# Will this change to a Trainium2 kernel pass its check?

The kernel runs 4 model parts in a row (lintf, samvit, mingru, tinystar) on the 8 cores of one Trainium2 chip. It is written with Tile and Bass and kept as a source tree under src/, which a build step joins into one file. The check builds it, runs it in the instruction-level simulator with the race detector on, and compares the outputs with a reference. The source before the change passes.

## The change

~~~diff
--- a/src/common/gelu.py
+++ b/src/common/gelu.py
@@ -1,19 +1,26 @@
 from src.common.isa import FN
 PER_BANK = 4
+def up(p, bank, tiles, rows, xT, w, units, ready):
+    deep = xT.shape[1]
+    for n, j in enumerate(tiles):
+        for k in range(deep):
+            lane = p.pe.after(ready, bank.free)
+            last = n == len(tiles) - 1 and k == deep - 1
+            m = (lane if last else lane.quiet).matmul(bank.ap[:, n * rows : (n + 1) * rows], w[:, k, units[j]], xT[:, k, :], start=k == 0, stop=k == deep - 1)
+    return m
+def gelu(p, hid, bank, tiles, cols, bias, m):
+    rows, marks = hid.shape[2], []
+    for n, j in enumerate(tiles):
+        marks.append(p.act.after(m).activation(hid[:, j, :], bank.ap[:, n * rows : (n + 1) * rows], FN.Gelu_apprx_tanh, bias=cols[:, bias + j : bias + j + 1]))
+    bank.free = marks[-1]
+    return marks
 def up_gelu(p, hid, xT, w, cols, bias, ring, ready, landed, per_bank=PER_BANK, units=None):
-    tiles, rows, deep = hid.shape[1], hid.shape[2], xT.shape[1]
+    tiles = hid.shape[1]
     units = units or [slice(j * 128, j * 128 + 128) for j in range(tiles)]
     marks = []
     for g in range(0, tiles, per_bank):
-        bank = p.bank[ring[(g // per_bank) % len(ring)]]
-        mine = range(g, min(g + per_bank, tiles))
-        for j in mine:
-            for k in range(deep):
-                lane = p.pe.after(ready, landed[g // per_bank], bank.free)
-                last = j == mine[-1] and k == deep - 1
-                m = (lane if last else lane.quiet).matmul(bank.ap[:, (j - g) * rows : (j - g + 1) * rows], w[:, k, units[j]], xT[:, k, :], start=k == 0, stop=k == deep - 1)
-        for j in mine:
-            marks.append(p.act.after(m).activation(hid[:, j, :], bank.ap[:, (j - g) * rows : (j - g + 1) * rows], FN.Gelu_apprx_tanh, bias=cols[:, bias + j : bias + j + 1]))
-        bank.free = marks[-1]
+        bank, mine = p.bank[ring[(g // per_bank) % len(ring)]], range(g, min(g + per_bank, tiles))
+        m = up(p, bank, mine, hid.shape[2], xT, w, units, [ready, landed[g // per_bank]])
+        marks += gelu(p, hid, bank, mine, cols, bias, m)
     return marks
 
--- a/src/lintf/mlp.py
+++ b/src/lintf/mlp.py
@@ -1,6 +1,6 @@
 from concourse import bass
 from src.common import exchange
-from src.common.gelu import up_gelu
+from src.common.gelu import gelu, up, up_gelu
 from src.common.isa import ALU, FN
 from src.common.mm import bias_row, chain
 from src.common.norm import centred, statistics
@@ -9,7 +9,7 @@
 from src.common.warm import pace, spin
 from src.lintf import config as C
 from src.lintf.mix import ALL, RESIDUAL
-PARTS = (4, 3)
+PARTS = (4, 1)
 def norm(p, x1, gap):
     t, cols, bank = p.t, p.t("l.cols"), p.bank[RESIDUAL]
     root = statistics(p, bank.ap, [ALL], t("stat"), t("mean"), t("root")[:, 0:1], C.EPS, x1)
@@ -29,13 +29,29 @@
         p.bank[b].free = m
         marks.append(m)
     return marks
-def product(p, slot, there):
-    t, part = p.t, p.bank[PARTS[slot]]
+def rows_of(p, slot):
+    return p.t("l.h2s")[:, slot, :].rearrange("p (k r) -> p k r", k=4)
+def product(p, there):
+    t, part = p.t, p.bank[PARTS[0]]
     landed = [p.stream.mark("l.up")] * 2
-    xT = t("l.h2s")[:, slot, :].rearrange("p (k r) -> p k r", k=4)
-    hid = up_gelu(p, t("l.hid")[:, slot, :, :], xT, t("l.up"), t("l.cols"), C.BIAS_UP, (0, 1), there, landed, units=hidden(8))
-    steps = [(t("l.hid")[:, slot, j, :], t("l.down")[:, j, :], hid[j], p.stream.mark(f"l.down{j // 4}")) for j in range(8)]
+    hid = up_gelu(p, t("l.hid"), rows_of(p, 0), t("l.up"), t("l.cols"), C.BIAS_UP, (0, 1), there, landed, units=hidden(8))
+    steps = [(t("l.hid")[:, j, :], t("l.down")[:, j, :], hid[j], p.stream.mark(f"l.down{j // 4}")) for j in range(8)]
     return chain(p, part.ap, steps, part.free)
+class Rest:
+    def __init__(self, p, there):
+        self.p, self.there, self.ups, self.hid = p, there, [], []
+    def up(self, half, bank):
+        p = self.p
+        tiles = range(4 * half, 4 * half + 4)
+        m = up(p, p.bank[bank], tiles, 128, rows_of(p, 1), p.t("l.up"), hidden(8), [self.there, p.stream.mark("l.up")])
+        self.ups.append((bank, tiles, m))
+    def gelu(self):
+        for bank, tiles, m in self.ups:
+            self.hid += gelu(self.p, self.p.t("l.rest"), self.p.bank[bank], tiles, self.p.t("l.cols"), C.BIAS_UP, m)
+    def down(self, half):
+        p, part = self.p, self.p.bank[PARTS[1]]
+        steps = [(p.t("l.rest")[:, j, :], p.t("l.down")[:, j, :], self.hid[j], p.stream.mark(f"l.down{half}")) for j in range(4 * half, 4 * half + 4)]
+        return chain(p, part.ap, steps, None if half else part.free, part="next" if half else "first")
 def stage(p, x1, gap, behind):
     t, bank = p.t, p.bank[RESIDUAL]
     spin(p, 2, 2)
@@ -47,14 +63,13 @@
     behind()
     spin(p, 2, 2)
     pace(p, 2, 3, t("l.xn"), h2)
-    return [product(p, slot, there[slot]) for slot in range(2)]
-def send(p, slot, side, part):
+    return product(p, there[0]), Rest(p, there[1])
+def share(p, slot, side, part):
     t, bank = p.t, p.bank[PARTS[slot]]
     own = 1 - side if slot == 0 else side
     residual = t("l.x1z")[:, bass.ds(own, 1), :].rearrange("p a n -> p (a n)")
     bank.free = p.dve.after(part, p.residual, p.empty).tensor_tensor(t("l.q")[:, slot, :], bank.ap, residual, ALU.add)
-    (sent,) = exchange.swap(p, (f"q{slot}", t("l.qfar")[:, slot, :], t("l.q")[:, slot, :], bank.free))
-    return sent, [sent.there, bank.free]
+    return f"q{slot}", t("l.qfar")[:, slot, :], t("l.q")[:, slot, :], bank.free
 def output(p, slot, ready):
     t, s = p.t, slice(slot, slot + 1)
     return p.dve.after(ready).tensor_tensor(t("l.y")[:, s, :], t("l.q")[:, s, :], t("l.qfar")[:, s, :], ALU.add)
--- a/src/lintf/plan.py
+++ b/src/lintf/plan.py
@@ -6,14 +6,17 @@
         ("l.wide_a", (2, 512), BF16),
         ("l.wide_m", (2, 512), BF16),
         ("l.bup", (128, 8), BF16),
-        ("l.cols", (128, 24), F32),
         ("l.rows", (5, 512), BF16),
     ]),
-    *pack("w1", 0, (A, M), [
+    *pack("const", 4480, (A, SAMVIT), [("l.cols", (128, 24), F32)]),
+    *pack("w1", 0, (A, A), [
         ("l.wk", (128, 4, 512), BF16),
         ("l.wv", (128, 4, 512), BF16),
         ("l.wq", (128, 4, 512), BF16),
         ("l.wo", (128, 4, 512), BF16),
+    ]),
+    *pack("w1", 14336, (M, SAMVIT), [("l.rest", (128, 8, 128), BF16)]),
+    *pack("w1", 16384, (A, SAMVIT), [
         ("l.up", (128, 4, 1024), BF16),
         ("l.down", (128, 8, 512), BF16),
     ]),
@@ -21,7 +24,7 @@
         ("l.q", (128, 2, 512), BF16),
         ("l.y", (128, 2, 512), BF16),
     ]),
-    *pack("w1", 36864, (A, M), [("l.x1z", (128, 2, 512), F32)]),
+    *pack("w1", 36864, (A, SAMVIT), [("l.x1z", (128, 2, 512), F32)]),
     *pack("act", 0, (A, M), [
         ("l.x", (128, 512), BF16),
         ("l.xn", (128, 512), BF16),
@@ -37,7 +40,7 @@
         ("l.mix", (128, 8, 64), BF16),
         ("l.mT", (128, 4, 128), BF16),
         ("l.h2T", (128, 4, 128), BF16),
-        ("l.hid", (128, 2, 8, 128), BF16),
+        ("l.hid", (128, 8, 128), BF16),
     ]),
 ]
 
--- a/src/mingru/mlp.py
+++ b/src/mingru/mlp.py
@@ -14,19 +14,20 @@
     t, bank = p.t, p.bank[RESIDUAL]
     steps = [(k, *step) for k in range(4) for step in ((t("m.y1")[:, tile(k)], t("m.order")), bias_col(p, t("m.rows"), 0, tile(k), C.ROWS))]
     return onto_tiles(p, rows_of(p, 0), steps, [y1, bank.free])
-def stage(p, trail):
+def stage(p, trail, other):
     t, rows, bank = p.t, C.ROWS, p.bank[RESIDUAL]
     x1, h2T = rows_of(p, 0), t("m.h2")[:, 0, :]
     steps = [(r, t("m.gT")[:, r, :]) for r in range(8)]
     m = turned_product(p, bank, t("m.wo"), steps, rows, 4, [trail.there, p.stream.mark("m.wo")], onto=True, pitch=C.BOTH)
     sq = p.act.after(m).activation(t("m.sq"), x1, FN.Square)
-    spin(p, 1, 2)
+    spin(p, 5, 2)
     gain = t("m.cols")[:, C.GAIN_M : C.GAIN_M + 4]
     h2 = rms_norm(p, h2T.rearrange("p (k r) -> p k r", k=4), x1, t("m.sq"), gain, (t("m.xg"), t("m.root")), C.EPS, p.bank[0], sq)
     p.act.engine.preload_act_table(FN.Silu)
     (far,) = exchange.swap(p, ("m_h2", t("m.h2")[:, 1, :], h2T, h2))
     p.stream.through("t.wq1", after=far.here)
-    spin(p, 1, 3)
+    send = other()
+    spin(p, 5, 3)
     hid, both = [], t("m.h2").rearrange("p s (k r) -> p s k r", k=4)
     for c, (gb, ub) in enumerate(RING):
         for b, w in ((gb, t("m.gate")), (ub, t("m.up"))):
@@ -40,12 +41,12 @@
     steps = [(j, t("m.hid")[:, j, :], hid[j // HALF], p.stream.mark("m.down")) for j in range(2 * HALF)]
     m = turned_product(p, bank, t("m.down"), steps, C.BOTH, 4, onto=True)
     share = p.dve.after(m).tensor_copy(t("m.pT"), rows_of(p, 1))
-    (swapped,) = exchange.swap(p, ("m_p", t("m.far"), t("m.pT").rearrange("p k r -> p (k r)"), share))
+    swapped, later = exchange.swap(p, ("m_p", t("m.far"), t("m.pT").rearrange("p k r -> p (k r)"), share), send)
     p.stream.through("t.down", after=swapped.here)
     other = t("m.far").rearrange("p (k r) -> p k r", k=4)
     parts = [p.dve.after(swapped.there, share).tensor_tensor(t("m.yT")[:, :, s], x1[:, :, s], other[:, :, s], ALU.add) for s in (slice(0, C.CRIT), slice(C.CRIT, rows))]
     bank.free = parts[1]
-    return parts[0]
+    return parts[0], [later.there, send[-1]]
 def output(p):
     t, bank = p.t, p.bank[1]
     m = rows_again(p, bank, t("m.yT"), p.bank[RESIDUAL].free)
--- a/src/mingru/plan.py
+++ b/src/mingru/plan.py
@@ -19,8 +19,8 @@
     *pack("w1", 0, ("m_scan", M), [
         ("m.gate", (128, 4, 768), BF16),
         ("m.up", (128, 4, 768), BF16),
-        ("m.down", (128, 6, 512), BF16),
     ]),
+    *pack("w2", 14336, ("m_scan", M), [("m.down", (128, 6, 512), BF16)]),
     *pack("act", 0, (A, T), [("m.y1", (64, 768), BF16)]),
     *pack("act", 2048, (A, M), [
         ("m.xq", (128, 4, 40), BF16),
--- a/src/samvit/attend.py
+++ b/src/samvit/attend.py
@@ -54,8 +54,6 @@
     v = p.dve.after(v).tensor_copy(t("s.v"), vb.ap[:, 0:384].rearrange("p (h f) -> p h f", h=6))
     vb.free = v
     return [q, k], v
-def stage(p, rows, gap):
-    hT = norm(p, rows)
-    gap()
-    return project(p, hT)
+def stage(p, rows):
+    return project(p, norm(p, rows))
 
--- a/src/samvit/mlp.py
+++ b/src/samvit/mlp.py
@@ -21,14 +21,14 @@
     t = p.t
     other = t("s.other").rearrange("p (k r) -> p k r", k=3)
     return [chain(p, out, [(other[:, k, :], t("s.far")[:, k, C.COLS[c]]) for k in range(3)], [heads.there, p.stream.mark("s.far")], part="next") for c, out in enumerate(halves(p, RESIDUAL))]
-def norm(p, x1):
+def norm(p, x1, rest):
     t, cols = p.t, p.t("s.cols")
     row = p.pairs[RESIDUAL][:, :, :].rearrange("p a f -> p (a f)")[:, 0:768]
     root, shift, negated = (t("root")[:, i : i + 1] for i in range(3))
     m = statistics(p, row, C.COLS, t("stat"), t("mean"), root, C.EPS, x1, negated)
     xn = centred_halves(p, t("s.xn"), p.pairs[RESIDUAL][:, :, :], t("mean"), root, negated, shift, m)
-    spin(p, 4, 2, after=p.steps[0])
-    spin(p, 4, 2, after=p.steps[1])
+    rest.up(0, 7)
+    spin(p, 4, 1, after=p.steps[1])
     turned = turn(p, t("s.xn"), (6, 0), (SIX[4:6], SIX[0:4]), xn)
     marks = []
     for lane, bank, m0, tiles in ((p.dve, 0, turned[1], range(0, 4)), (p.act, 6, turned[0], range(4, 6))):
@@ -37,19 +37,19 @@
                        C.column(cols, C.TILES_M, k, C.GAIN_M), C.column(cols, C.TILES_M, k, C.BIAS_M), m0)
         p.bank[bank].free = m
         marks.append(m)
-    spin(p, 4, 4, after=turned[1])
+    rest.up(1, 5)
     xh = p.act.after(xn).activation(t("s.xh"), row, FN.Copy, scale=0.5)
     p.act.engine.preload_act_table(FN.Gelu_apprx_tanh)
     p.bank[2 * RESIDUAL].free = p.bank[2 * RESIDUAL + 1].free = xh
     return marks, xh
-def stage(p, heads, gap):
+def stage(p, heads, rest):
     t = p.t
     p.stream.unpark("m.vec", "t.vec")
     x1 = projected(p, heads)
-    spin(p, 4, 3)
-    h2, xh = norm(p, x1)
-    gap()
+    spin(p, 4, 2)
+    h2, xh = norm(p, x1, rest)
     hid = up_gelu(p, t("s.hid"), t("s.h2T"), t("s.up"), t("s.cols"), C.BIAS_UP, (0, 1, 6, 7), h2, [p.stream.mark("s.up0", "s.up1", "s.up2")] * 3, units=hidden(12))
+    rest.gelu()
     roots(p)
     sent = []
     for c, out in enumerate(halves(p, PARTIAL)):
--- a/src/schedule.py
+++ b/src/schedule.py
@@ -53,21 +53,18 @@
             s_attend.empty(p)
             p.stream.unpark("s.vec", "s.rows")
             p.stream.through("l.down1", after=states.here)
-            parts = l_mlp.stage(p, l_mix.stage(p, k, states), lambda: s_attend.ahead(p), lambda: s_attend.prepare(p))
+            part, rest = l_mlp.stage(p, l_mix.stage(p, k, states), lambda: s_attend.ahead(p), lambda: s_attend.prepare(p))
             norm.roots(p)
-            rows, ready = l_mlp.send(p, 0, side, parts[0])
+            send = l_mlp.share(p, 0, side, part)
+            (rows,) = exchange.swap(p, send)
             p.stream.through("s.up2", after=rows.here)
-            late = lambda: rest.append(l_mlp.send(p, 1, side, parts[1])[1])
-            rest = []
-            qk, v = s_attend.stage(p, l_mlp.output(p, 0, ready), late)
+            qk, v = s_attend.stage(p, l_mlp.output(p, 0, [rows.there, send[-1]]))
             folds = m_windows.prepare(p)
             mT = s_scores.stage(p, qk, v)
             (heads,) = exchange.swap(p, ("heads", t("s.other"), t("s.mT").rearrange("p j r -> p (j r)"), mT))
             p.stream.through("t.kn1", after=heads.here)
             s_mlp.early(p, mT)
-            own = lambda rank: t("l.y")[:, 1 - rank // 4, :]
-            other_work = lambda: exchange.to_first(p, "y0", [(slots.by_rank(p.gathered["y0"]), own)], l_mlp.output(p, 1, rest))
-            halves, tails = s_mlp.stage(p, heads, other_work)
+            halves, tails = s_mlp.stage(p, heads, rest)
             p.stream.through("m.wo", after=halves.here)
             ready = m_windows.ahead(p)
             piece = m_windows.stage(p, folds, ready, halves.there)
@@ -77,22 +74,25 @@
             y1 = m_windows.rows(p, tails.there)
             t_query.ahead(p)
             p.dve.after(p.stream.mark("t.vec")).tensor_scalar(t("t.eighth"), t("t.rows")[0:2, :], 0.125, None, ALU.mult)
+            rest.down(0)
             t_keys.turn(p, range(0, 5), (4, 5, 6, 7))
-            warm.spin(p, 1, 2)
             g = m_scan.stage(p, pieces, ready)
             norm.roots(p)
             trail = exchange.scatter(p, "trail", t("m.gT"), t("m.g"), g)
             p.stream.through("m.down", after=trail.here)
             m_mlp.early(p, y1)
+            part = rest.down(1)
             t_keys.turn(p, range(5, 12), (3, 4, 5, 6))
-            warm.spin(p, 1, 1)
-            y2 = m_mlp.stage(p, trail)
+            y2, q1 = m_mlp.stage(p, trail, lambda: l_mlp.share(p, 1, side, part))
             t_query.prepare(p, pieces.here)
             q, k, hT = t_query.stage(p, y2)
             outs = [(slots.by_fours(p.gathered[name]), lambda rank, name=name: t("m." + name)) for name in ("y1", "y2")]
             mT = t_attend.stage(p, q, k, hT, lambda: exchange.to_first(p, "y1y2", outs, [y1, m_mlp.output(p)]))
             h2 = t_mlp.project(p, mT)
+            y0 = l_mlp.output(p, 1, q1)
             h2s = exchange.gather(p, "h2s", t("t.h2s"), t("t.h2T").rearrange("p k r -> p (k r)"), h2)
+            own = lambda rank: t("l.y")[:, 1 - rank // 4, :]
+            exchange.to_first(p, "y0", [(slots.by_rank(p.gathered["y0"]), own)], y0)
             for name in p.gathered:
                 p.foreign.append((h2s.here.sem, h2s.here.count, p.gathered[name]))
             t_mlp.rows(p)
@@ -101,10 +101,10 @@
             shares = exchange.scatter(p, "shares", t("t.shares"), t("t.part"), part, "R p (S c) -> S p R c")
             exchange.gather(p, "all", t("t.all"), t("t.y"), t_total.stage(p, shares))
         with tc.If(core == 0):
-            outputs.copy(p, p.outs[0], p.gathered["y0"], 8)
             outputs.copy(p, p.outs[1], p.gathered["y1"], 4)
             n = 8 * m_config.CRIT
             outputs.copy(p, p.outs[2][m_config.LENGTH - n :, :], p.gathered["y2"][:n, :], 3)
             outputs.copy(p, p.outs[2][: m_config.LENGTH - n, :], p.gathered["y2"][n:, :], 7)
+            outputs.copy(p, p.outs[0], p.gathered["y0"], 8)
         nc.scalar.dma_start(out=p.outs[3], in_=t("t.all").rearrange("p s c -> p (s c)"))
 
~~~

## Review

In the two plan files the diff moves l.cols and m.down, adds l.rest and gives l.up, l.down and l.x1z a longer lifetime, through pack calls with a region name, an offset and a lifetime pair. Which files call or define pack, and which regions, offsets and lifetimes do the other tensors have?

~~~text
$ grep -rnE 'pack\(|SAMVIT|^[A-Z_, ]+ = .*range|"w[0-9]"|"const"' src
src/tinystar/config.py:7:GAIN_A, BIAS_A, GAIN_M, BIAS_M, BIAS_Q, BIAS_O, BIAS_UP = range(0, 42, 6)
src/tinystar/config.py:9:ROW_O, ROW_DOWN, ROW_K, ROW_V = range(4)
src/tinystar/plan.py:5:    *pack("const", 4608, ("s_attend", S), [
src/tinystar/plan.py:11:    *pack("const", 15616, (FIRST, S), [
src/tinystar/plan.py:17:    *pack("w4", 0, (FIRST, A), [
src/tinystar/plan.py:21:    *pack("w4", 18432, ("s_mlp", A), [("t.kT", (128, 12, 3, 128), BF16)]),
src/tinystar/plan.py:22:    *pack("w1", 36864, ("m_scan", A), [
src/tinystar/plan.py:27:    *pack("w2", 20480, ("m_scan", S), [
src/tinystar/plan.py:32:    *pack("act", 2048, (A, S), [
src/tinystar/plan.py:47:    *pack("act", 4096, (A, S), [
src/tinystar/plan.py:54:    *pack("w2", 0, (A, S), [
src/tinystar/plan.py:58:    *pack("w2", 9216, (M, S), [
src/samvit/config.py:3:GAIN_A, BIAS_A, GAIN_M, BIAS_M = range(4)
src/samvit/config.py:6:ROW_O, ROW_DOWN, ROW_V = range(3)
src/samvit/plan.py:5:    *pack("const", 7360, (FIRST, M), [
src/samvit/plan.py:13:    *pack("w2", 0, (FIRST, M), [
src/samvit/plan.py:22:    *pack("w4", 18432, (FIRST, A), [("s.hank", (128, 6, 224), BF16)]),
src/samvit/plan.py:23:    *pack("act", 0, (A, M), [
src/samvit/plan.py:27:    *pack("act", 4096, (A, M), [
src/samvit/plan.py:36:    *pack("act", 11392, (A, A), [
src/samvit/plan.py:40:    *pack("act", 11392, (M, M), [
src/common/isa.py:8:GROUP = [list(range(CORES))]
src/common/slots.py:3:PLAN = pack("recv", 0, ("l_attend", "t_sum"), [
src/common/slots.py:16:]) + pack("const", 5504, ("l_attend", "t_sum"), [("t.all", (96, 8, 96), BF16)])
src/common/arena.py:5:    "const": 19968,
src/common/arena.py:6:    "w1": 49152,
src/common/arena.py:7:    "w2": 61440,
src/common/arena.py:8:    "w3": 11264,
src/common/arena.py:9:    "w4": 27648,
src/common/arena.py:18:def pack(region, start, span, items):
src/common/consts.py:5:PLAN = pack("const", 0, (FIRST, LAST), [
src/common/vectors.py:4:FOUR = [every(4, k) for k in range(4)]
src/common/vectors.py:5:SIX = [every(6, k) for k in range(6)]
src/common/vectors.py:6:JOINED = FOUR + [every(2, k, 512) for k in range(2)]
src/common/vectors.py:7:REPEATED = FOUR + [every(2, k) for k in range(2)]
src/mingru/plan.py:5:    *pack("const", 1024, ("s_attend", M), [
src/mingru/plan.py:13:    *pack("w3", 0, (FIRST, M), [
src/mingru/plan.py:19:    *pack("w1", 0, ("m_scan", M), [
src/mingru/plan.py:24:    *pack("act", 0, (A, T), [("m.y1", (64, 768), BF16)]),
src/mingru/plan.py:25:    *pack("act", 2048, (A, M), [
(50 lines in all)
~~~

The printed list shows pack defined in src/common/arena.py line 18 and src/tinystar/plan.py line 22 placing tensors in w1 from 36864 with first stage m_scan, the offset at which l.x1z now lives until SAMVIT. How does arena.py order its stages, and does it refuse or guard overlapping spans?

~~~text
$ cat -n src/common/arena.py | sed -n '1,70p'
1	from concourse import mybir
2	from src.common.isa import BF16, F32
3	STAGES = ("l_attend", "l_mlp", "s_attend", "s_mlp", "m_scan", "m_gates", "m_mlp", "t_attend", "t_mlp", "t_sum")
4	SIZES = {
5	    "const": 19968,
6	    "w1": 49152,
7	    "w2": 61440,
8	    "w3": 11264,
9	    "w4": 27648,
10	    "recv": 17664,
11	    "act": 22528,
12	}
13	START = {}
14	for _name, _size in SIZES.items():
15	    START[_name] = sum(SIZES[k] for k in START)
16	TOTAL = sum(SIZES.values())
17	WIDTH = {BF16: 2, F32: 4}
18	def pack(region, start, span, items):
19	    out, at = [], start
20	    for name, shape, dtype in items:
21	        free = WIDTH[dtype]
22	        for n in shape[1:]:
23	            free *= n
24	        out.append((name, START[region] + at, free, shape, dtype, (STAGES.index(span[0]), STAGES.index(span[1]))))
25	        at += (free + 31) // 32 * 32
26	    assert at <= SIZES[region], f"{region}: {at} bytes packed, {SIZES[region]} in the region"
27	    return out
28	def check(plan):
29	    assert len({p[0] for p in plan}) == len(plan), "two tensors of one name"
30	    for i, (a, at, n, _, _, span) in enumerate(plan):
31	        for b, bt, m, _, _, other in plan[:i]:
32	            if at < bt + m and bt < at + n and span[0] <= other[1] and other[0] <= span[1]:
33	                raise AssertionError(f"{a} and {b} share bytes in one stage")
34	class Arena:
35	    def __init__(self, tc, plan, stack):
36	        check(plan)
37	        nc = self.nc = tc.nc
38	        base = (nc.sbuf_base + 63) // 64 * 64
39	        pad = base - nc.sbuf_base
40	        stack.enter_context(nc.sbuf_tensor("arena", [128, TOTAL + pad], mybir.dt.uint8))
41	        self.plan = {p[0]: p for p in plan}
42	        self.base, self.placed = base, {}
43	        self.pairs = [stack.enter_context(nc.psum_tensor(f"pair{i}", [128, 2, 512], F32)) for i in range(4)]
44	    def ap(self, name):
45	        if name not in self.placed:
46	            _, at, _, shape, dtype, _ = self.plan[name]
47	            self.placed[name] = self.nc.alloc_sbuf_tensor_at(name, list(shape), dtype, offset=self.base + at)
48	        t = self.placed[name]
49	        return t[tuple(slice(None) for _ in shape_of(t))]
50	def shape_of(t):
51	    return t.shape
~~~

The printed list also shows packs in src/tinystar/plan.py at w1 36864, w2 20480 and w2 0; the one at w1 36864 can meet l.x1z. Which tensors, with which sizes and lifetimes, lie there?

~~~text
$ cat -n src/tinystar/plan.py | sed -n '1,70p'
1	from src.common.arena import pack
2	from src.common.isa import BF16, F32
3	FIRST, A, M, S = "l_attend", "t_attend", "t_mlp", "t_sum"
4	PLAN = [
5	    *pack("const", 4608, ("s_attend", S), [
6	        ("t.cols", (128, 40), F32),
7	        ("t.tall", (39, 128), BF16),
8	        ("t.sel", (12, 96), BF16),
9	        ("t.swap", (128, 128), BF16),
10	    ]),
11	    *pack("const", 15616, (FIRST, S), [
12	        ("t.rows", (4, 768), BF16),
13	        ("t.eighth", (2, 768), BF16),
14	        ("t.pick", (12, 96), F32),
15	        ("t.void", (1, 63), BF16),
16	    ]),
17	    *pack("w4", 0, (FIRST, A), [
18	        ("t.kn", (128, 12, 6, 64), BF16),
19	        ("t.vn", (128, 12, 6, 64), BF16),
20	    ]),
21	    *pack("w4", 18432, ("s_mlp", A), [("t.kT", (128, 12, 3, 128), BF16)]),
22	    *pack("w1", 36864, ("m_scan", A), [
23	        ("t.wq", (128, 6, 768), BF16),
24	        ("t.wk", (128, 6, 2, 64), BF16),
25	        ("t.wv", (128, 6, 64), BF16),
26	    ]),
27	    *pack("w2", 20480, ("m_scan", S), [
28	        ("t.wo", (128, 6, 768), BF16),
29	        ("t.up", (128, 6, 384), BF16),
30	        ("t.down", (128, 3, 768), BF16),
31	    ]),
32	    *pack("act", 2048, (A, S), [
33	        ("t.c", (128, 6, 12), F32),
34	        ("t.sq", (128, 6, 12), BF16),
35	        ("t.cg", (128, 6, 12), F32),
36	        ("t.root", (128, 12), F32),
37	        ("t.hT", (128, 6, 12), BF16),
38	        ("t.xb", (128, 6, 12), BF16),
39	        ("t.qT", (128, 6, 12), BF16),
40	        ("t.vnew", (12, 64), BF16),
41	        ("t.top", (128, 3), F32),
42	        ("t.tot", (128, 3), F32),
43	        ("t.inv", (128, 3), F32),
44	        ("t.mT", (128, 6, 12), BF16),
45	        ("t.h2T", (128, 6, 12), BF16),
46	    ]),
47	    *pack("act", 4096, (A, S), [
48	        ("t.qq", (128, 12, 32), BF16),
49	        ("t.mix", (128, 3, 64), BF16),
50	        ("t.x1", (12, 768), BF16),
51	        ("t.hid", (128, 3, 96), BF16),
52	        ("t.res", (128, 6, 12), F32),
53	    ]),
54	    *pack("w2", 0, (A, S), [
55	        ("t.pr", (128, 3, 2, 384), BF16),
56	        ("t.prT", (128, 3, 6, 128), BF16),
57	    ]),
58	    *pack("w2", 9216, (M, S), [
59	        ("t.part", (96, 768), BF16),
60	        ("t.y", (96, 96), BF16),
61	    ]),
62	]
~~~

arena.py lines 28 to 33 compare byte ranges and declared stage spans, not the real accesses, and src/tinystar/plan.py lines 22 to 23 start t.wq at w1 36864 from m_scan, the offset at which l.x1z starts in the diff. Open hazards: l.x1z against t.wq, l.rest and l.up and l.down against w1, l.cols against const, m.down against w2, swap semaphores, PSUM banks. How does src/lintf/plan.py declare SAMVIT and the rest?

~~~text
$ cat -n src/lintf/plan.py | sed -n '1,45p'
1	from src.common.arena import pack
2	from src.common.isa import BF16, F32
3	A, M, SAMVIT = "l_attend", "l_mlp", "s_mlp"
4	PLAN = [
5	    *pack("const", 1024, (A, M), [
6	        ("l.wide_a", (2, 512), BF16),
7	        ("l.wide_m", (2, 512), BF16),
8	        ("l.bup", (128, 8), BF16),
9	        ("l.cols", (128, 24), F32),
10	        ("l.rows", (5, 512), BF16),
11	    ]),
12	    *pack("w1", 0, (A, M), [
13	        ("l.wk", (128, 4, 512), BF16),
14	        ("l.wv", (128, 4, 512), BF16),
15	        ("l.wq", (128, 4, 512), BF16),
16	        ("l.wo", (128, 4, 512), BF16),
17	        ("l.up", (128, 4, 1024), BF16),
18	        ("l.down", (128, 8, 512), BF16),
19	    ]),
20	    *pack("w1", 32768, (M, SAMVIT), [
21	        ("l.q", (128, 2, 512), BF16),
22	        ("l.y", (128, 2, 512), BF16),
23	    ]),
24	    *pack("w1", 36864, (A, M), [("l.x1z", (128, 2, 512), F32)]),
25	    *pack("act", 0, (A, M), [
26	        ("l.x", (128, 512), BF16),
27	        ("l.xn", (128, 512), BF16),
28	        ("l.hT", (128, 4, 128), BF16),
29	        ("l.low", (128, 512), F32),
30	        ("l.exp", (128, 512), F32),
31	        ("l.k", (128, 512), BF16),
32	        ("l.v", (128, 8, 65), BF16),
33	        ("l.mine", (128, 4, 65), BF16),
34	        ("l.state", (128, 4, 65), BF16),
35	        ("l.qT", (128, 4, 128), BF16),
36	        ("l.den", (128, 2, 4, 1), F32),
37	        ("l.mix", (128, 8, 64), BF16),
38	        ("l.mT", (128, 4, 128), BF16),
39	        ("l.h2T", (128, 4, 128), BF16),
40	        ("l.hid", (128, 2, 8, 128), BF16),
41	    ]),
42	]
~~~

src/lintf/plan.py line 3 sets SAMVIT to s_mlp, so the declared span of l.x1z ends before t.wq begins, although the diff calls share for slot 1 from the m_mlp stage after p.stream.through of t.wq1. When does the stream in src/common/stream.py, the object behind p.stream in the diff, start each load, and what does through with after wait for?

~~~text
$ cat -n src/common/stream.py | sed -n '1,75p'
1	from src.common.isa import F32
2	from src.common.lanes import Mark
3	RING = 32
4	IN_FLIGHT = 4_000_000
5	class Batch:
6	    def __init__(self, name, loads, queue="sync"):
7	        self.name, self.loads, self.queue = name, loads, queue
8	class Stream:
9	    def __init__(self, program):
10	        self.nc = program.nc
11	        self.ring = [program.tc.alloc_semaphore(f"load{i}") for i in range(RING)]
12	        self.order, self.issued, self.parked = [], 0, {}
13	        self.begin()
14	    def begin(self):
15	        self.count, self.live, self.done, self.flying = [0] * RING, {}, [], []
16	    def add(self, batches):
17	        self.order += batches
18	    def through(self, name, after=None):
19	        self.hold(after)
20	        while True:
21	            batch = self.order.pop(0)
22	            self.issue(batch)
23	            if batch.name == name:
24	                return
25	    def park(self, batches):
26	        self.parked |= {b.name: b for b in batches}
27	    def unpark(self, *names):
28	        for name in names:
29	            self.issue(self.parked.pop(name))
30	    def hold(self, mark):
31	        if mark is not None:
32	            self.nc.sync.wait_ge(mark.sem, mark.count)
33	    def issue(self, batch):
34	        self.live[batch.name] = self.load(batch.loads, getattr(self.nc, batch.queue))
35	    def load(self, loads, engine):
36	        slot = self.issued % RING
37	        self.issued += 1
38	        if self.count[slot]:
39	            engine.wait_ge(self.ring[slot], self.count[slot])
40	        self.count[slot] += 16 * len(loads)
41	        mark = Mark(self.ring[slot], self.count[slot])
42	        if engine is self.nc.sync:
43	            self.make_room(sum(size_of(dst) for dst, _ in loads), mark)
44	        for dst, src in loads:
45	            engine.dma_start(out=dst, in_=src).then_inc(self.ring[slot], 16)
46	        self.done += [(mark, dst) for dst, _ in loads]
47	        return mark
48	    def make_room(self, size, mark):
49	        while self.flying and sum(n for n, _ in self.flying) + size > IN_FLIGHT:
50	            _, oldest = self.flying.pop(0)
51	            self.nc.sync.wait_ge(oldest.sem, oldest.count)
52	        self.flying.append((size, mark))
53	    def mark(self, *names):
54	        return [self.live.get(n) for n in names]
55	    def finish(self, done):
56	        for mark, ap in self.done:
57	            t = ap.tensor
58	            done.setdefault((mark.sem, mark.count), []).append(t[tuple(slice(None) for _ in t.shape)])
59	def size_of(ap):
60	    n = 4 if ap.dtype == F32 else 2
61	    for k in ap.shape:
62	        n *= k
63	    return n
~~~

src/common/stream.py lines 18 to 52 make the sync queue wait for the after mark, then issue every batch up to the named one, with waits on older loads (ring slot, bytes in flight); nothing there waits for readers of the old bytes. Which batch contains t.wq, in what order do batches stand, and which lines read or write l.x1z?

~~~text
$ grep -rnE 't\.wq|t\.wk|t\.wv|Batch\(|stream\.(through|add|park|unpark)|l\.x1z|l\.h2s|l\.cols|"m\.down"|order \+=' src
src/tinystar/query.py:31:    p.doubled = p.dve.after(p.stream.mark("t.wk")).tensor_copy(t("t.wk")[:, :, 1, :], t("t.wk")[:, :, 0, :])
src/tinystar/query.py:34:        q = chain(p, qb.ap[:, j * B : j * B + B], cols_by(t("t.hT"), t("t.wq"), tile(j)), [hT, p.stream.mark("t.wq0", "t.wq1"), qb.free])
src/tinystar/query.py:48:    wk = t("t.wk").rearrange("p k a e -> p k (a e)")
src/tinystar/query.py:54:    steps = rows_by(t("t.hT"), t("t.wv"), slice(0, 64)) + [bias_row(p, t("t.rows"), C.ROW_V, slice(0, 64), B)]
src/tinystar/query.py:55:    v = chain(p, vb.ap[:B, 0:64], steps, [hT, vb.free, p.stream.mark("t.wv")])
src/tinystar/plan.py:23:        ("t.wq", (128, 6, 768), BF16),
src/tinystar/plan.py:24:        ("t.wk", (128, 6, 2, 64), BF16),
src/tinystar/plan.py:25:        ("t.wv", (128, 6, 64), BF16),
src/tinystar/loads.py:15:        batches.append(Batch(f"t.{name}n{m}", loads))
src/tinystar/loads.py:26:        return Batch(f"t.{to or name}", pieces(t("t." + name), plain(i(src)), first, last, 2))
src/tinystar/loads.py:30:        Batch("t.vec", tall_loads([i(n) for n in C.TALL], t("t.tall")) + [
src/tinystar/loads.py:39:        Batch("t.pick", [(t("t.pick"), table[bass.ds(core, 1), :, :].rearrange("a i n -> (a i) n"))]),
src/tinystar/loads.py:43:    new = [Batch("t.wk", [(t("t.wk")[:, :, 0, :], plain(i("w_k")))]), Batch("t.wv", [(t("t.wv"), plain(i("w_v")))])]
src/tinystar/loads.py:45:        deep("wo", "w_o", 0, 6), deep("up", "w_up", 0, 6), Batch("t.down", [(t("t.down"), plain(i("w_down")))])]
src/samvit/mlp.py:47:    p.stream.unpark("m.vec", "t.vec")
src/samvit/loads.py:11:    w = lambda name, src: Batch("s." + name, list(zip((t("s." + name)[:, 0:4, :], t("s." + name)[:, 4:6, :]), tiled(i(src), joined=True))))
src/samvit/loads.py:13:        Batch("s.vec", wide_loads([i(n) for n in C.WIDE], t("s.wide")) + tall_loads([i(n) for n in C.TALL], t("s.tall")) + [column_load(i("b_up"), t("s.bup"))]),
src/samvit/loads.py:14:        Batch("s.rows", wide_loads([i(n) for n in C.ROWS], t("s.rows"))),
src/samvit/loads.py:17:        Batch("s.hank", [(t("s.hank")[0:32, :, :], bass.AP(i("pos_bias").tensor, 384, [[1, 32], [1023, 6], [1, 224]]))]),
src/samvit/loads.py:21:        Batch("s.own", pieces(t("s.own"), pick(half), 0, 3)),
src/samvit/loads.py:22:        Batch("s.far", pieces(t("s.far"), pick(1 - half), 0, 3)),
src/samvit/loads.py:23:        *[Batch(f"s.up{c}", pieces(t("s.up"), up, 2 * c, 2 * c + 2)) for c in range(3)],
src/samvit/loads.py:24:        *[Batch(f"s.down{c}", pieces(t("s.down"), down, 4 * c, 4 * c + 4, 2)) for c in range(3)],
src/samvit/attend.py:11:    m = p.pool.memset(p.t("l.x1z")[:, 1, :], 0.0)
src/schedule.py:34:        p.stream.park(small)
src/schedule.py:36:        p.stream.add(batches)
src/schedule.py:41:        p.stream.add(l_loads.batches(p))
src/schedule.py:45:            p.stream.through("l.rows2")
src/schedule.py:54:            p.stream.unpark("s.vec", "s.rows")
src/schedule.py:55:            p.stream.through("l.down1", after=states.here)
src/schedule.py:59:            p.stream.through("s.up2", after=rows.here)
src/schedule.py:66:            p.stream.through("t.kn1", after=heads.here)
src/schedule.py:71:            p.stream.through("m.wo", after=halves.here)
src/schedule.py:76:            p.stream.through("m.up", after=pieces.here)
src/schedule.py:85:            p.stream.through("m.down", after=trail.here)
src/common/slots.py:5:    ("l.h2s", (128, 2, 512), BF16),
src/common/stream.py:17:        self.order += batches
src/mingru/mlp.py:28:    p.stream.through("t.wq1", after=far.here)
src/mingru/mlp.py:40:    steps = [(j, t("m.hid")[:, j, :], hid[j // HALF], p.stream.mark("m.down")) for j in range(2 * HALF)]
src/mingru/mlp.py:41:    m = turned_product(p, bank, t("m.down"), steps, C.BOTH, 4, onto=True)
(65 lines in all)
~~~

The list shows t.wq1 issued at src/mingru/mlp.py line 28 after far.here and t.wq read at src/tinystar/query.py line 34, and src/tinystar/loads.py line 26 builds batches through Batch with pieces. Which batch writes the first pieces of t.wq, and in what order do t.wk, t.wq0, t.wq1 stand relative to m.down and t.wo?

~~~text
$ cat -n src/tinystar/loads.py | sed -n '1,50p'
1	import numpy as np
2	from concourse import bass
3	from src.common.stream import Batch
4	from src.common.vectors import pieces, plain, tall_loads
5	from src.tinystar import config as C
6	def cache(p, core, name, tile):
7	    src = p.ins[f"tinystar_{name}_past"].rearrange("(m s j) o n e -> m s j (o n) e", m=3, s=8)
8	    batches = []
9	    for m in range(3):
10	        mine = src[m, bass.ds(core, 1), :, :, :].rearrange("s j n e -> (s j) n e")
11	        rows, loads = slice(4 * m, 4 * m + 4), []
12	        for part, first, deep in ((tile[0:64, rows, :, :], 0, 6), (tile[64:128, rows, 0:5, :], 384, 5)):
13	            keys = mine[:, first : first + 64 * deep, :].rearrange("j (p t) e -> p j t e", t=deep)
14	            loads.append((part, keys))
15	        batches.append(Batch(f"t.{name}n{m}", loads))
16	    return batches
17	def selection():
18	    out = np.zeros((8, 12, 96), np.float32)
19	    for r in range(8):
20	        for i in range(12):
21	            out[r, i, 32 * (i // 4) + 4 * r + i % 4] = 1
22	    return out
23	def batches(p, core):
24	    i, t = (lambda n: p.ins["tinystar_" + n]), p.t
25	    def deep(name, src, first, last, to=None):
26	        return Batch(f"t.{to or name}", pieces(t("t." + name), plain(i(src)), first, last, 2))
27	    row = lambda n: i(n).rearrange("(a n) -> a n", a=1)
28	    table = p.nc.inline_tensor(selection(), name="row_selection")
29	    small = [
30	        Batch("t.vec", tall_loads([i(n) for n in C.TALL], t("t.tall")) + [
31	            (t("t.rows")[0:1, :], row("b_o")),
32	            (t("t.rows")[1:2, :], row("b_down")),
33	            (t("t.rows")[2:3, 0:64], row("b_k")),
34	            (t("t.rows")[2:3, 64:128], row("b_k")),
35	            (t("t.rows")[3:4, 0:64], row("b_v")),
36	        ], "scalar"),
37	    ]
38	    keys = [
39	        Batch("t.pick", [(t("t.pick"), table[bass.ds(core, 1), :, :].rearrange("a i n -> (a i) n"))]),
40	        *cache(p, core, "k", t("t.kn")),
41	    ]
42	    values = cache(p, core, "v", t("t.vn"))
43	    new = [Batch("t.wk", [(t("t.wk")[:, :, 0, :], plain(i("w_k")))]), Batch("t.wv", [(t("t.wv"), plain(i("w_v")))])]
44	    return small, keys, values, [deep("wq", "w_q", 0, 4, "wq0"), deep("wq", "w_q", 4, 6, "wq1"), *new], [
45	        deep("wo", "w_o", 0, 6), deep("up", "w_up", 0, 6), Batch("t.down", [(t("t.down"), plain(i("w_down")))])]
~~~

src/tinystar/loads.py line 44 puts wq0 (k 0 to 3, 1536 bytes each from 36864, so to 43008) directly before wq1; it covers l.x1z at 36864 to 40960. The slot 1 read of l.x1z now follows line 28 of mlp.py. In what order does src/schedule.py add batches, and does any earlier through or wait change when wq0 is issued?

~~~text
$ cat -n src/schedule.py | sed -n '24,100p'
24	from src.tinystar import mlp as t_mlp
25	from src.tinystar import plan as t_plan
26	from src.tinystar import query as t_query
27	from src.tinystar import total as t_total
28	PLAN = [*consts.PLAN, *slots.PLAN, *l_plan.PLAN, *s_plan.PLAN, *m_plan.PLAN, *t_plan.PLAN]
29	def fill(p, core):
30	    s_small, s_weights = s_loads.batches(p, core)
31	    m_small, gates, m_wo, m_mlp_weights = m_loads.batches(p)
32	    t_small, keys, values, t_first, t_late = t_loads.batches(p, core)
33	    for small in (s_small, m_small, t_small):
34	        p.stream.park(small)
35	    for batches in (s_weights, gates, keys, m_wo, m_mlp_weights, t_first, values, t_late):
36	        p.stream.add(batches)
37	def run(tc, ins, outs):
38	    with ExitStack() as stack, tc.manual_schedule():
39	        p = Program(tc, ins, outs, PLAN, stack)
40	        t, nc = p.t, p.nc
41	        p.stream.add(l_loads.batches(p))
42	        side = nc.vector.snap(nc.vector.partition_id() // 4)
43	        p.gathered = slots.gathered(p)
44	        with p.section("stack"):
45	            p.stream.through("l.rows2")
46	            core = nc.sync.partition_id()
47	            fill(p, core)
48	            norm.roots(p)
49	            consts.make(p)
50	            nc.gpsimd.remote_dma_hostgen_rebase()
51	            k, mine = l_attend.stage(p)
52	            states = exchange.gather(p, "states", t("l.states"), t("l.mine").rearrange("p j f -> p (j f)"), mine)
53	            s_attend.empty(p)
54	            p.stream.unpark("s.vec", "s.rows")
55	            p.stream.through("l.down1", after=states.here)
56	            parts = l_mlp.stage(p, l_mix.stage(p, k, states), lambda: s_attend.ahead(p), lambda: s_attend.prepare(p))
57	            norm.roots(p)
58	            rows, ready = l_mlp.send(p, 0, side, parts[0])
59	            p.stream.through("s.up2", after=rows.here)
60	            late = lambda: rest.append(l_mlp.send(p, 1, side, parts[1])[1])
61	            rest = []
62	            qk, v = s_attend.stage(p, l_mlp.output(p, 0, ready), late)
63	            folds = m_windows.prepare(p)
64	            mT = s_scores.stage(p, qk, v)
65	            (heads,) = exchange.swap(p, ("heads", t("s.other"), t("s.mT").rearrange("p j r -> p (j r)"), mT))
66	            p.stream.through("t.kn1", after=heads.here)
67	            s_mlp.early(p, mT)
68	            own = lambda rank: t("l.y")[:, 1 - rank // 4, :]
69	            other_work = lambda: exchange.to_first(p, "y0", [(slots.by_rank(p.gathered["y0"]), own)], l_mlp.output(p, 1, rest))
70	            halves, tails = s_mlp.stage(p, heads, other_work)
71	            p.stream.through("m.wo", after=halves.here)
72	            ready = m_windows.ahead(p)
73	            piece = m_windows.stage(p, folds, ready, halves.there)
74	            p.act.engine.preload_act_table(FN.Silu)
75	            pieces = exchange.gather(p, "pieces", t("m.pieces"), t("m.piece").rearrange("p k r -> p (k r)"), piece)
76	            p.stream.through("m.up", after=pieces.here)
77	            y1 = m_windows.rows(p, tails.there)
78	            t_query.ahead(p)
79	            p.dve.after(p.stream.mark("t.vec")).tensor_scalar(t("t.eighth"), t("t.rows")[0:2, :], 0.125, None, ALU.mult)
80	            t_keys.turn(p, range(0, 5), (4, 5, 6, 7))
81	            warm.spin(p, 1, 2)
82	            g = m_scan.stage(p, pieces, ready)
83	            norm.roots(p)
84	            trail = exchange.scatter(p, "trail", t("m.gT"), t("m.g"), g)
85	            p.stream.through("m.down", after=trail.here)
86	            m_mlp.early(p, y1)
87	            t_keys.turn(p, range(5, 12), (3, 4, 5, 6))
88	            warm.spin(p, 1, 1)
89	            y2 = m_mlp.stage(p, trail)
90	            t_query.prepare(p, pieces.here)
91	            q, k, hT = t_query.stage(p, y2)
92	            outs = [(slots.by_fours(p.gathered[name]), lambda rank, name=name: t("m." + name)) for name in ("y1", "y2")]
93	            mT = t_attend.stage(p, q, k, hT, lambda: exchange.to_first(p, "y1y2", outs, [y1, m_mlp.output(p)]))
94	            h2 = t_mlp.project(p, mT)
95	            h2s = exchange.gather(p, "h2s", t("t.h2s"), t("t.h2T").rearrange("p k r -> p (k r)"), h2)
96	            for name in p.gathered:
97	                p.foreign.append((h2s.here.sem, h2s.here.count, p.gathered[name]))
98	            t_mlp.rows(p)
99	            warm.spin(p, 6, 2)
100	            part = t_mlp.stage(p, h2s)
~~~

src/schedule.py line 35 puts t_first after m_mlp_weights, so after m.down at line 85 the next batch is wq0, issued at mlp.py line 28; line 38 enters manual_schedule. Does the section code add any wait between readers and loads, through Program, finish or foreign, and how are here marks made?

~~~text
$ grep -rnE 'foreign|finish|manual_schedule|\.here|here=|class (Program|Sent|Lane|Mark)|def (swap|section|after|gather|hold)|tracking|overlap' src/common
src/common/slots.py:18:def gathered(p):
src/common/stream.py:30:    def hold(self, mark):
src/common/stream.py:55:    def finish(self, done):
src/common/lanes.py:2:class Mark:
src/common/lanes.py:10:class Lane:
src/common/lanes.py:17:    def after(self, *marks):
src/common/exchange.py:7:class Sent:
src/common/exchange.py:9:        self.here, self.there = here, there
src/common/exchange.py:13:    p.foreign += [(arrived, n, dst), (sent, m, src)]
src/common/exchange.py:29:def gather(p, name, every, mine, ready):
src/common/exchange.py:33:def swap(p, *sends):
src/common/exchange.py:55:    p.foreign += [(ends[k][0], n, slots[k]) for k in range(2)] + [(sent, 16, mine)]
src/common/exchange.py:74:        p.foreign += [(arrived, len(pieces) * TO_FIRST, gathered), (sent, len(pieces) * 16, mine(0))]
src/common/program.py:8:class Program:
src/common/program.py:25:    def section(self, name):
src/common/program.py:34:            self.foreign = []
src/common/program.py:36:            self.stream.finish(done)
src/common/program.py:37:            for sem, count, ap in self.foreign:
~~~

src/common/program.py calls stream.finish(done) at line 36 and goes through the foreign entries from line 37, and src/common/exchange.py line 9 stores here; those lines do not show whether a wait is added or what here counts. What does here count, which engine sends a swap and in what order do the two sends of the new double swap wait?

~~~text
$ cat -n src/common/exchange.py | sed -n '1,58p'
1	from concourse.libnrt import CoreAddress, get_dma_mask_from_physical, logical_to_physical_core_id
2	from concourse.replica_groups import get_cc_xor_peer_info
3	from src.common.isa import GROUP
4	from src.common.lanes import Mark
5	CORES_PER_NODE = 128
6	TO_FIRST = 4 * 16 + 4 * 8
7	class Sent:
8	    def __init__(self, here, there):
9	        self.here, self.there = here, there
10	def _semaphores(p, name):
11	    return [p.tc.alloc_semaphore(f"{name}_{end}", fresh=True) for end in ("in", "out")]
12	def _track(p, arrived, n, dst, sent, m, src):
13	    p.foreign += [(arrived, n, dst), (sent, m, src)]
14	    return Sent(Mark(sent, m), Mark(arrived, n))
15	def flat(marks):
16	    if isinstance(marks, (list, tuple)):
17	        return [m for part in marks for m in flat(part)]
18	    return [] if marks is None else [marks]
19	def _broadcast(p, name, dst, src, ready, **how):
20	    arrived, sent = _semaphores(p, name)
21	    pool, last = p.nc.gpsimd, flat(ready)
22	    p.pool.after(last[:-1])
23	    if not p.entered:
24	        how["bir_kernel_barrier"], p.entered = GROUP, True
25	    trigger = pool.remote_dma_broadcast_einops(dst, src, remote_sem=arrived, local_sem=sent, **how)
26	    if last:
27	        trigger.wait_op(last[-1].sem, last[-1].count, "sem-ge")
28	    return _track(p, arrived, trigger.ins.remote_sem_inc(), dst, sent, pool.remote_dma_broadcast_local_sem_inc, src)
29	def gather(p, name, every, mine, ready):
30	    return _broadcast(p, name, every, mine, ready, repeat="R p f -> S p R f")
31	def scatter(p, name, out, mine, ready, pattern="R p S f -> S p R f", **sizes):
32	    return _broadcast(p, name, out, mine, ready, rearrange=pattern, sizes=sizes or None)
33	def swap(p, *sends):
34	    ends = [_semaphores(p, name) for name, *_ in sends]
35	    pool = p.nc.gpsimd
36	    for arm in pool.switch_core_id(n=CORES_PER_NODE):
37	        peer = get_cc_xor_peer_info(arm.logical, 4)
38	        for (arrived, sent), (_, theirs, mine, ready) in zip(ends, sends):
39	            for m in flat(ready):
40	                pool.wait_ge(m.sem, m.count)
41	            pool.remote_dma(theirs, mine, remote_sem=arrived, local_sem=sent, pid=peer.peer_pid, routing_id=peer.peer_routing_id, dma_engine_mask=peer.peer_dma_mask)
42	    n = bin(peer.peer_dma_mask).count("1")
43	    return [_track(p, arrived, n, theirs, sent, n, mine) for (arrived, sent), (_, theirs, mine, _) in zip(ends, sends)]
44	def share(p, name, slots, mine, ready):
45	    ends = [_semaphores(p, f"{name}{k}") for k in range(2)]
46	    pool, sent = p.nc.gpsimd, ends[0][1]
47	    for arm in pool.switch_core_id(n=CORES_PER_NODE):
48	        peer, self_ = get_cc_xor_peer_info(arm.logical, 4), CoreAddress.from_physical(logical_to_physical_core_id(arm.logical))
49	        slot = 1 - arm.logical % 8 // 4
50	        for m in flat(ready):
51	            pool.wait_ge(m.sem, m.count)
52	        for pid, rid, mask in ((peer.peer_pid, peer.peer_routing_id, peer.peer_dma_mask), (self_.pnc, self_.rid, 0xFFFF & ~peer.peer_dma_mask)):
53	            pool.remote_dma(slots[slot], mine, remote_sem=ends[slot][0], local_sem=sent, pid=pid, routing_id=rid, dma_engine_mask=mask)
54	    n = bin(peer.peer_dma_mask).count("1")
55	    p.foreign += [(ends[k][0], n, slots[k]) for k in range(2)] + [(sent, 16, mine)]
56	    return [Mark(end[0], n) for end in ends], Mark(sent, 16)
57	def to_first(p, name, pieces, ready):
58	    arrived, sent = _semaphores(p, name)
~~~

src/common/exchange.py lines 12 to 14 and 33 to 43 make here the local sent count of the m_h2 swap, which waits only for h2, so it carries no order from a later share. What does lib/concourse show of how the simulator's race detector judges a DMA write against an engine read?

~~~text
$ grep -rnE '[Rr]ace.?[Dd]etect|happens.before|vector clock|data race|WAR |race condition' lib/concourse
(library or docs, not printed)
~~~

The lines found show sender clocks in lib/concourse/race_detector.pyi and, in lib/concourse/timeline_sim.py, a setting (detect_race_conditions) that runs one detector per core; they do not say which rule it uses, likely clocks. Bank 1 during m_scan stays unchecked. Following src/common/program.py lines 25 to 37: does a section add any wait between a reader of l.x1z and the load of t.wq?

~~~text
$ cat -n src/common/program.py | sed -n '1,60p'
1	from contextlib import contextmanager
2	from src.common.arena import Arena
3	from src.common.lanes import EPOCH, Lane
4	from src.common.stream import Stream
5	class Bank:
6	    def __init__(self, ap):
7	        self.ap, self.free = ap, None
8	class Program:
9	    def __init__(self, tc, ins, outs, plan, stack):
10	        self.tc, self.nc = tc, tc.nc
11	        nc = tc.nc
12	        self.ins = {k: v[tuple(slice(None) for _ in v.shape)] for k, v in ins.items()}
13	        self.outs = [v[:, :] for v in outs]
14	        engines = dict(pe=nc.tensor, act=nc.scalar, dve=nc.vector, pool=nc.gpsimd)
15	        self.lanes = {k: Lane(k, e, tc.alloc_semaphore("lane_" + k)) for k, e in engines.items()}
16	        self.pe, self.act, self.dve, self.pool = (self.lanes[k] for k in engines)
17	        self.arena = Arena(tc, plan, stack)
18	        self.pairs = self.arena.pairs
19	        self.bank = [Bank(self.pairs[i // 2][:, i % 2, :]) for i in range(8)]
20	        self.stream = Stream(self)
21	        self.entered = False
22	    def t(self, name):
23	        return self.arena.ap(name)
24	    @contextmanager
25	    def section(self, name):
26	        done = {}
27	        EPOCH[0] += 1
28	        with self.tc.tile_critical(name=name, done=done):
29	            for lane in self.lanes.values():
30	                lane.begin()
31	            for bank in self.bank:
32	                bank.free = None
33	            self.stream.begin()
34	            self.foreign = []
35	            yield
36	            self.stream.finish(done)
37	            for sem, count, ap in self.foreign:
38	                done.setdefault((sem, count), []).append(whole(ap))
39	            for lane in self.lanes.values():
40	                assert lane.covered, f"{name}: the last instructions of {lane.name} raise nothing"
41	                if lane.count:
42	                    done.setdefault((lane.sem, lane.count), []).extend(whole(a) for a in lane.touched.values())
43	def whole(ap):
44	    t = ap.tensor
45	    return t[tuple(slice(None) for _ in t.shape)]
~~~

The last lines show no wait of a section between the two: src/common/program.py lines 36 to 42 collect completion counts into done. So the slot 1 read of l.x1z and the wq0 load have no edge between them. Bank 1 during m_scan and the y0 order stay open. Does the check on the changed kernel report the l.x1z and t.wq conflict?

## Verdict

1. The change defers the slot 1 half of the lintf MLP. share for slot 1, which reads l.x1z on DVE, moves from the s_attend gap into m_mlp.stage, after p.stream.through("t.wq1", after=far.here).
2. Placement: l.x1z lies at w1 36864 to 40960 (2 x 512 x 4 bytes). t.wq starts at 36864 (src/tinystar/plan.py 22-23); wq0 holds k 0 to 3 (src/tinystar/loads.py 44), 4 x 768 x 2 = 6144 bytes, to 43008, so it covers l.x1z entirely.
3. arena.py 28-33 compares bytes and declared stages, not the real accesses: SAMVIT is s_mlp, t.wq starts at m_scan, so this pair builds although the real read lies in m_mlp.
4. Before, the read was made in s_attend, far ahead of that load. Now stream.py 18-52 makes the sync queue wait for far.here alone, besides ring and in-flight counts of older loads. By exchange.py 33-43 far.here is the local sent count of m_h2, which waits for h2 only. The share is emitted later, and program.py 25-42 shows no wait between the two. Nothing orders the DVE read with the wq0 write; if the read likely comes first in time, values survive but the detector still sees the pair.
5. Closed on bytes: l.cols ends at 4480 + 96 = 4576, below t.cols at 4608; l.rest at 14336 lies above m.up's end at 12288.
6. Open: bank 1 during m_scan, m.down in w2 against samvit readers, y0 delivery order. The certain missing order in step 4 weighs most: data race.

Forecast: data race.

## The check

~~~text
tile_stack_lintf_samvit_mingru_tinystar.py: 46 modules, 1739 lines
E   concourse.bass_interp.WorkerRaceCondition: Worker process crashed during simulation: 1 (exit code 1), 2 (exit code 1), 3 (exit code 1), 4 (exit code 1), 5 (exit code 1), 6 (exit code 1), 7 (exit code 1), 8 (exit code 1)
E   Worker 1 raised bass_rust.RaceCondition: Single-core race (core 0)
E   WRITE(timed_kernel/t.wq_157) without proper synchronization with prior op READ(timed_kernel/l.x1z_278) which is DVE instruction #75, but this WRITE is only synchronized with DVE instructions through #74. The current op is SDMA packets on HWDGE queue of SP (qSPDynamicHW) engines 0,1,2,3,4,5,6,7,8,9,10,11,12,13,14,15 (#70 on engine 0).
E   Prior Instruction I-3167 : DVE TensorTensor out=[dt.bfloat16@timed_kernel/l.q_1194_set+512:[[1024, 128], [1, 512]]] in=[dt.float32@pair0_set+512:[[1024, 128], [1, 512]], dt.float32@timed_kernel/l.x1z_278_set:R[DVE_tmp_6298][[1024, 128], [1, 512]]] op=AluOpType.add  update:S[lane_dve]++1 layer=timed_kernel
E   Current Instruction I-3163 :  SP DMACopy wait:S[load4]>=80 out=[dt.bfloat16@timed_kernel/t.wq_157_set:[[4608, 128], [768, 2], [1, 768]]] in=[dt.bfloat16@tinystar_w_q_set:[[768, 128], [98304, 2], [1, 768]]] queue=qSPDynamicHW mode=Copy oob_is_err=True cce_op=AluOpType.bypass single_packet=False ant_dge_precooked=True  update:S[load8]+=16 layer=timed_kernel
E   Prior READ AP: PhysicalAccessPattern(ap=[[1024, 128], [1, 512]], offset=0, dtype=dt.float32, dynamic_ap_info=None, memref='timed_kernel/l.x1z_278', memsetref='timed_kernel/l.x1z_278_set', shape_register=None, bass_ap=None)
E   Current WRITE AP: PhysicalAccessPattern(ap=[[4608, 128], [768, 2], [1, 768]], offset=0, dtype=dt.bfloat16, dynamic_ap_info=None, memref='timed_kernel/t.wq_157', memsetref='timed_kernel/t.wq_157_set', shape_register=None, bass_ap=None)
E   Shadow view of prior READ:289
E   Shadow view of current WRITE:1043
E   Prior Instruction Traceback:
E     File "test_sim_stack_lintf_samvit_mingru_tinystar.py", line 1161, in test_tile_stack_lintf_samvit_mingru_tinystar
E       _rtest()
E     File "test_sim_stack_lintf_samvit_mingru_tinystar.py", line 867, in test_tile_stack_lintf_samvit_mingru_tinystar
E       _ret = tile_stack_lintf_samvit_mingru_tinystar_kernel(tc, ins, outs)
E     File "src/main.py:18, in tile_stack_lintf_samvit_mingru_tinystar_kernel
E       schedule__run(tc, ins, outs)
E     File "src/schedule.py:86, in schedule__run
E       y2, q1 = mingru_mlp__stage(p, trail, lambda: lintf_mlp__share(p, 1, side, part))
E     File "src/mingru/mlp.py:29, in mingru_mlp__stage
E       send = other()
E     File "src/schedule.py:86, in <lambda>
E       y2, q1 = mingru_mlp__stage(p, trail, lambda: lintf_mlp__share(p, 1, side, part))
E     File "src/lintf/mlp.py:71, in lintf_mlp__share
E       bank.free = p.dve.after(part, p.residual, p.empty).tensor_tensor(t("l.q")[:, slot, :], bank.ap, residual, common_isa__ALU.add)
E     File "src/common/lanes.py:38, in <lambda>
E       return lambda *args, **how: self.issue(op, True, args, how)
E     File "src/common/lanes.py:30, in issue
E       inst = getattr(self.engine, op)(*args, **how)
E   Current Instruction Traceback:
E     File "test_sim_stack_lintf_samvit_mingru_tinystar.py", line 1161, in test_tile_stack_lintf_samvit_mingru_tinystar
E       _rtest()
E     File "test_sim_stack_lintf_samvit_mingru_tinystar.py", line 867, in test_tile_stack_lintf_samvit_mingru_tinystar
E       _ret = tile_stack_lintf_samvit_mingru_tinystar_kernel(tc, ins, outs)
E     File "src/main.py:18, in tile_stack_lintf_samvit_mingru_tinystar_kernel
E       schedule__run(tc, ins, outs)
E     File "src/schedule.py:86, in schedule__run
E       y2, q1 = mingru_mlp__stage(p, trail, lambda: lintf_mlp__share(p, 1, side, part))
E     File "src/mingru/mlp.py:28, in mingru_mlp__stage
E       p.stream.through("t.wq1", after=far.here)
E     File "src/common/stream.py:22, in through
...
E     File "src/common/stream.py:45, in load
E       engine.dma_start(out=dst, in_=src).then_inc(self.ring[slot], 16)
E   caused by RuntimeError: in instruction I-3163: OpDebugInfo(OpDebugInfoData { op_name: None, tensorizer_id: None, filename: Some("tile_stack_lintf_samvit_mingru_tinystar.py"), lineno: Some(148), bass_funcname: Some("common_stream__Stream.load"), kernel_name: Some("test_tile_stack_lintf_samvit_mingru_tinystar:timed_kernel"), 
E   (The other workers' errors are in this exception's `raised`, and on stderr.)
1 failed
~~~

## Finding the cause

The check reports the conflict: the t.wq write I-3163 covers DVE instructions through 74, the l.x1z read I-3167 is number 75. A patch could hold the sync queue for the share. What exactly stands around line 28 of the changed src/mingru/mlp.py, and what does the new call order offer for a wait?

~~~text
$ cat -n src/mingru/mlp.py | sed -n '1,55p'
1	from src.common import exchange
2	from src.common.isa import ALU, FN
3	from src.common.mm import bias_col, chain
4	from src.common.thin import onto_tiles, rms_norm, rows_again, tile, turned_product, view
5	from src.common.turn import bf16
6	from src.common.warm import spin
7	from src.mingru import config as C
8	RESIDUAL = 7
9	RING = ((1, 2), (3, 4))
10	HALF = 3
11	def rows_of(p, who):
12	    return view(p.bank[RESIDUAL], 4, C.BOTH)[:, :, who * C.ROWS : (who + 1) * C.ROWS]
13	def early(p, y1):
14	    t, bank = p.t, p.bank[RESIDUAL]
15	    steps = [(k, *step) for k in range(4) for step in ((t("m.y1")[:, tile(k)], t("m.order")), bias_col(p, t("m.rows"), 0, tile(k), C.ROWS))]
16	    return onto_tiles(p, rows_of(p, 0), steps, [y1, bank.free])
17	def stage(p, trail, other):
18	    t, rows, bank = p.t, C.ROWS, p.bank[RESIDUAL]
19	    x1, h2T = rows_of(p, 0), t("m.h2")[:, 0, :]
20	    steps = [(r, t("m.gT")[:, r, :]) for r in range(8)]
21	    m = turned_product(p, bank, t("m.wo"), steps, rows, 4, [trail.there, p.stream.mark("m.wo")], onto=True, pitch=C.BOTH)
22	    sq = p.act.after(m).activation(t("m.sq"), x1, FN.Square)
23	    spin(p, 5, 2)
24	    gain = t("m.cols")[:, C.GAIN_M : C.GAIN_M + 4]
25	    h2 = rms_norm(p, h2T.rearrange("p (k r) -> p k r", k=4), x1, t("m.sq"), gain, (t("m.xg"), t("m.root")), C.EPS, p.bank[0], sq)
26	    p.act.engine.preload_act_table(FN.Silu)
27	    (far,) = exchange.swap(p, ("m_h2", t("m.h2")[:, 1, :], h2T, h2))
28	    p.stream.through("t.wq1", after=far.here)
29	    send = other()
30	    spin(p, 5, 3)
31	    hid, both = [], t("m.h2").rearrange("p s (k r) -> p s k r", k=4)
32	    for c, (gb, ub) in enumerate(RING):
33	        for b, w in ((gb, t("m.gate")), (ub, t("m.up"))):
34	            for n in range(HALF):
35	                cols = slice(n * C.BOTH, (n + 1) * C.BOTH)
36	                m = chain(p, p.bank[b].ap[:, cols], [(w[:, k, tile(HALF * c + n)], both[:, :, k, :]) for k in range(4)], [h2, far.there, p.stream.mark("m.gate", "m.up"), p.bank[b].free])
37	            if b == gb:
38	                g = p.act.after(m).activation(t("m.sg")[:, HALF * c : HALF * c + HALF, :], view(p.bank[gb], HALF, C.BOTH), FN.Silu)
39	        hid.append(p.dve.after(m, g).tensor_tensor(t("m.hid")[:, HALF * c : HALF * c + HALF, :], view(p.bank[ub], HALF, C.BOTH), t("m.sg")[:, HALF * c : HALF * c + HALF, :], ALU.mult))
40	        p.bank[gb].free, p.bank[ub].free = g, hid[-1]
41	    steps = [(j, t("m.hid")[:, j, :], hid[j // HALF], p.stream.mark("m.down")) for j in range(2 * HALF)]
42	    m = turned_product(p, bank, t("m.down"), steps, C.BOTH, 4, onto=True)
43	    share = p.dve.after(m).tensor_copy(t("m.pT"), rows_of(p, 1))
44	    swapped, later = exchange.swap(p, ("m_p", t("m.far"), t("m.pT").rearrange("p k r -> p (k r)"), share), send)
45	    p.stream.through("t.down", after=swapped.here)
46	    other = t("m.far").rearrange("p (k r) -> p k r", k=4)
47	    parts = [p.dve.after(swapped.there, share).tensor_tensor(t("m.yT")[:, :, s], x1[:, :, s], other[:, :, s], ALU.add) for s in (slice(0, C.CRIT), slice(C.CRIT, rows))]
48	    bank.free = parts[1]
49	    return parts[0], [later.there, send[-1]]
50	def output(p):
51	    t, bank = p.t, p.bank[1]
52	    m = rows_again(p, bank, t("m.yT"), p.bank[RESIDUAL].free)
53	    bank.free = p.act.after(m).copy(t("m.y2"), bf16(bank, C.ROWS)[:, 0:512])
54	    return bank.free
~~~

The traceback names src/common/lanes.py lines 30 and 38, where the share is issued and its mark would come from; a sync wait on that mark needs it to be one Mark with a count. What does issue return, and does after drop waits already covered?

~~~text
$ cat -n src/common/lanes.py | sed -n '1,60p'
1	EPOCH = [0]
2	class Mark:
3	    def __init__(self, sem, count):
4	        self.sem, self.count, self.epoch = sem, count, EPOCH[0]
5	class Quiet:
6	    def __init__(self, lane):
7	        self.lane = lane
8	    def __getattr__(self, op):
9	        return lambda *args, **how: self.lane.issue(op, False, args, how)
10	class Lane:
11	    def __init__(self, name, engine, sem):
12	        self.name, self.engine, self.sem = name, engine, sem
13	        self.quiet = Quiet(self)
14	        self.begin()
15	    def begin(self):
16	        self.count, self.covered, self.seen, self.touched = 0, True, {}, {}
17	    def after(self, *marks):
18	        for m in marks:
19	            if isinstance(m, (list, tuple)):
20	                self.after(*m)
21	            elif m is not None and m.epoch == EPOCH[0] and self.seen.get(id(m.sem), 0) < m.count:
22	                self.engine.wait_ge(m.sem, m.count)
23	                self.seen[id(m.sem)] = m.count
24	        return self
25	    def issue(self, op, marked, args, how):
26	        for a in (*args, *how.values()):
27	            tensor = getattr(a, "tensor", None)
28	            if tensor is not None and tensor.name not in self.touched:
29	                self.touched[tensor.name] = a
30	        inst = getattr(self.engine, op)(*args, **how)
31	        self.covered = marked
32	        if not marked:
33	            return None
34	        inst.then_inc(self.sem, 1)
35	        self.count += 1
36	        return Mark(self.sem, self.count)
37	    def __getattr__(self, op):
38	        return lambda *args, **how: self.issue(op, True, args, how)
~~~

Lane marks hold a semaphore and count, so send[-1] in mlp.py line 29 is one DVE mark that hold accepts. Three earlier open points remain: bank 1 kept by rest.down across m_scan, m.down in w2 against samvit readers, and the y0 delivery. Which lines in src/mingru use bank 1 or spin between rest.down(0) and the share, by name or ring?

~~~text
$ grep -rnE 'bank\[|spin\(p|RING|PARTS|_BANK|pairs\[' src/mingru
src/mingru/windows.py:17:    t, bank = p.t, p.bank[0]
src/mingru/windows.py:25:    return rms_norm(p, t("m.piece"), t("m.xq"), t("m.sq"), gain, (t("m.xg"), t("m.root")), C.EPS, p.bank[1], [sq, ready])
src/mingru/windows.py:27:    t, fold, low, high = p.t, p.t("m.fold"), p.bank[2], p.bank[3]
src/mingru/mlp.py:9:RING = ((1, 2), (3, 4))
src/mingru/mlp.py:12:    return view(p.bank[RESIDUAL], 4, C.BOTH)[:, :, who * C.ROWS : (who + 1) * C.ROWS]
src/mingru/mlp.py:14:    t, bank = p.t, p.bank[RESIDUAL]
src/mingru/mlp.py:18:    t, rows, bank = p.t, C.ROWS, p.bank[RESIDUAL]
src/mingru/mlp.py:23:    spin(p, 5, 2)
src/mingru/mlp.py:25:    h2 = rms_norm(p, h2T.rearrange("p (k r) -> p k r", k=4), x1, t("m.sq"), gain, (t("m.xg"), t("m.root")), C.EPS, p.bank[0], sq)
src/mingru/mlp.py:30:    spin(p, 5, 3)
src/mingru/mlp.py:32:    for c, (gb, ub) in enumerate(RING):
src/mingru/mlp.py:36:                m = chain(p, p.bank[b].ap[:, cols], [(w[:, k, tile(HALF * c + n)], both[:, :, k, :]) for k in range(4)], [h2, far.there, p.stream.mark("m.gate", "m.up"), p.bank[b].free])
src/mingru/mlp.py:38:                g = p.act.after(m).activation(t("m.sg")[:, HALF * c : HALF * c + HALF, :], view(p.bank[gb], HALF, C.BOTH), FN.Silu)
src/mingru/mlp.py:39:        hid.append(p.dve.after(m, g).tensor_tensor(t("m.hid")[:, HALF * c : HALF * c + HALF, :], view(p.bank[ub], HALF, C.BOTH), t("m.sg")[:, HALF * c : HALF * c + HALF, :], ALU.mult))
src/mingru/mlp.py:40:        p.bank[gb].free, p.bank[ub].free = g, hid[-1]
src/mingru/mlp.py:51:    t, bank = p.t, p.bank[1]
src/mingru/mlp.py:52:    m = rows_again(p, bank, t("m.yT"), p.bank[RESIDUAL].free)
src/mingru/scan.py:6:    f, u, y = (p.bank[b].ap[:, 0 : C.LENGTH] for b in (4, 5, 6))
src/mingru/scan.py:9:    mf, mu, my = chain(p, f, over(t("m.wf")), [pieces.there, p.stream.mark("m.wf", "m.wu", "m.wy"), [p.bank[b].free for b in (4, 5, 6)]]), chain(p, u, over(t("m.wu"))), chain(p, y, over(t("m.wy")))
src/mingru/scan.py:16:    p.bank[4].free, p.bank[5].free, p.bank[6].free = a, d, s
~~~

The mingru listing bears on bank 1; another open point is the y0 send, which the change places after the h2s gather. How does to_first in src/common/exchange.py count arrivals, and does the changed order leave its completion known to the section?

~~~text
$ cat -n src/common/exchange.py | sed -n '57,80p'
57	def to_first(p, name, pieces, ready):
58	    arrived, sent = _semaphores(p, name)
59	    pool = p.nc.gpsimd
60	    for arm in pool.switch_core_id(n=CORES_PER_NODE):
61	        rank = arm.logical % 8
62	        here, there = (logical_to_physical_core_id(k) for k in (arm.logical, arm.logical - rank))
63	        first, mask = CoreAddress.from_physical(there), get_dma_mask_from_physical(here, there)
64	        for m in flat(ready):
65	            pool.wait_ge(m.sem, m.count)
66	        for gathered, mine in pieces:
67	            pool.remote_dma(gathered[rank], mine(rank), remote_sem=arrived, local_sem=sent, pid=first.pnc, routing_id=first.rid, dma_engine_mask=mask)
68	        own = len(pieces) * bin(mask).count("1")
69	        if rank:
70	            pool.nop().then_inc(arrived, len(pieces) * TO_FIRST)
71	        if own < len(pieces) * 16:
72	            pool.nop().then_inc(sent, len(pieces) * 16 - own)
73	    for gathered, mine in pieces:
74	        p.foreign += [(arrived, len(pieces) * TO_FIRST, gathered), (sent, len(pieces) * 16, mine(0))]
~~~

scan.py lines 6 to 16 use banks 4, 5 and 6, and windows.py line 25 uses bank 1 in a stage called before rest.down(0). to_first still counts arrivals on a fresh semaphore that it adds to foreign. Neither shows a second fault. Does making the sync queue wait for the share before wq0 cure the reported race?

The message names a WRITE of t.wq by the SP queue (I-3163) that is ordered only after DVE instruction 74, while DVE instruction 75 (I-3167), the share for slot 1 in src/lintf/mlp.py line 71, reads l.x1z. Both tensors begin at w1 36864; wq0 writes k 0 to 3 there. The load is issued at src/mingru/mlp.py line 28 once far.here is reached, and far.here follows h2, while line 29 issues the share after it, with no mark going back to the sync queue. Moving the share into m_mlp.stage set this off; arena.check stayed silent because the plan declares l.x1z only until s_mlp.

~~~diff
--- a/src/mingru/mlp.py
+++ b/src/mingru/mlp.py
@@ -25,8 +25,9 @@
     h2 = rms_norm(p, h2T.rearrange("p (k r) -> p k r", k=4), x1, t("m.sq"), gain, (t("m.xg"), t("m.root")), C.EPS, p.bank[0], sq)
     p.act.engine.preload_act_table(FN.Silu)
     (far,) = exchange.swap(p, ("m_h2", t("m.h2")[:, 1, :], h2T, h2))
+    send = other()
+    p.stream.hold(send[-1])
     p.stream.through("t.wq1", after=far.here)
-    send = other()
     spin(p, 5, 3)
     hid, both = [], t("m.h2").rearrange("p s (k r) -> p s k r", k=4)
     for c, (gb, ub) in enumerate(RING):
~~~

The sync queue waits for the DVE share and for far.here before wq0, so the l.x1z read is ordered first and the race report should disappear. The share waits on PE work already ahead of it, so a deadlock is unlikely. The check likely passes.

~~~text
tile_stack_lintf_samvit_mingru_tinystar.py: 46 modules, 1740 lines
Relative error of output 0 in the simulator: 3.418e-03
Relative error of output 1 in the simulator: 4.462e-03
Relative error of output 2 in the simulator: 5.449e-03
Relative error of output 3 in the simulator: 6.430e-03
1 passed
~~~

The fix was run again with one part left out at a time (lines of the changed kernel):
- src/mingru/mlp.py:28: needed; without it: E   NameError: name 'send' is not defined
- src/mingru/mlp.py:29: needed; without it: E   concourse.bass_interp.WorkerRaceCondition: Worker process crashed during simulation: 1 (exit code 1), 2 (exit code 1), 3 (exit code 1), 4 (exit code 1), 5 (exit code 1), 6 (exit code 1), 7 (exit c

## Why

The change moves the slot 1 share, a DVE read of l.x1z, into m_mlp.stage in src/mingru/mlp.py, after the line that issues wq0 and wq1. l.x1z and t.wq both start at w1 36864 with declared stages that do not meet, so arena.check allowed the pair. Before that load the sync queue waited for far.here, the sent count of the m_h2 swap, which follows h2, not the share. The run reported a RaceCondition: the t.wq write was synchronized with DVE through instruction 74, the l.x1z read being 75. Issuing the share first and holding the sync queue on its mark passed; without the hold a WorkerRaceCondition came back, its pair not printed.

Here the kernel passed where the wq0 load was ordered after the last l.x1z read, and a race was reported where no printed wait ordered it so.

Read before the verdict: src/common/arena.py:1-70, src/tinystar/plan.py:1-70, src/lintf/plan.py:1-45, src/common/stream.py:1-75, src/tinystar/loads.py:1-50, src/schedule.py:24-100, src/common/exchange.py:1-58, src/common/program.py:1-60.
